# Will this change to a Trainium2 kernel pass its check?

The kernel runs 3 model parts in a row (unet, mamba780, pythia1b) on the 8 cores of one Trainium2 chip. It is written with Tile and Bass and kept as a source tree under src/, which a build step joins into one file. The check builds it, runs it in the instruction-level simulator with the race detector on, and compares the outputs with a reference. The source before the change passes.

## The change

~~~diff
--- a/src/mamba/prep.py
+++ b/src/mamba/prep.py
@@ -1,7 +1,8 @@
 from concourse import mybir
-from src.common.norm import rsqrt
+from src.common.norm import rsqrt_act
+from src.common.tables import LOGS, preload
 from src.common.warm import busy
-from src.mamba.config import CH, EPS, OWN, POS
+from src.mamba.config import CH, OWN, POS
 from src.mamba.plan import G_A
 ALU = mybir.AluOpType
 ACT = mybir.ActivationFunctionType
@@ -11,6 +12,7 @@
     nc, a = k.nc, k.arena
     T, A, V = nc.tensor, nc.scalar, nc.vector
     y0, h, ss, rs, junk, col, res, ident = [a[f"y0.{i}"] for i in range(3)], *(a["ma." + n] for n in ("h", "ss", "rs", "junk", "col", "res")), a["ident"]
+    preload(k, LOGS)
     def squares(i):
         s.act.chain(A)
         s.act.up(A.activation(out=junk[:, 0:CUT], in_=y0[i][:, 0:CUT], func=ACT.Square, accum_out=ss[:, i, 0:1]))
@@ -50,26 +52,27 @@
     s.act.hold(V, squared)
     s.dve.chain(V)
     s.dve.up(V.tensor_reduce(out=rs[:, :], in_=ss[:, :, :], axis=mybir.AxisListType.X, op=ALU.add))
-    s.dve.hold(nc.gpsimd)
-    rsqrt(k, s, rs[:, :], rs[:, :], EPS, 1.0 / CH)
-    s.pool.owns(rs)
+    s.dve.hold(A)
+    rsqrt_act(k, s, rs[:, :], rs[:, :], 1.0 / CH)
+    s.act.owns(rs)
     keep(2)
     keep(3)
-    s.pe.hold(V, kept)
-    tail = a.half(RES)[:, 0:320].rearrange("p (c t) -> p c t", t=32)
-    s.dve.up(V.tensor_copy(out=res[:, 0:10, :], in_=tail[:, :, 8:32]))
-    s.dve.up(V.tensor_copy(out=res[:, 10:12, :], in_=tail[:, 0:2, 8:32]))
+    def residual():
+        s.pe.hold(V, kept)
+        tail = a.half(RES)[:, 0:320].rearrange("p (c t) -> p c t", t=32)
+        s.dve.up(V.tensor_copy(out=res[:, 0:10, :], in_=tail[:, :, 8:32]))
+        s.dve.up(V.tensor_copy(out=res[:, 10:12, :], in_=tail[:, 0:2, 8:32]))
     s.dve.owns(res, junk, ss)
     for c in (s.pe, s.act, s.dve):
         c.owns(*y0)
     s.pe.owns(ident)
     s.act.owns(col, junk, ss)
     s.dve.owns(col)
-    return [ready[c] for c in range(OWN)]
+    return [ready[c] for c in range(OWN)], residual
 def scale(k, s):
     nc, a = k.nc, k.arena
     V, T, dg, rs = nc.vector, nc.tensor, a["ma.dg"], a["ma.rs"]
-    s.pool.hold(V)
+    s.act.hold(V)
     for i in range(3):
         n = s.dve.up(V.tensor_scalar(out=dg[:, i, :], in0=a["eye"][:, :], scalar1=rs[:, i : i + 1], scalar2=None, op0=ALU.mult))
     s.dve.hold(T, n)
--- a/src/mamba/project.py
+++ b/src/mamba/project.py
@@ -70,7 +70,7 @@
             for head in (2 * m, 2 * m + 1):
                 decay.spread(k, s, head, ready, spent)
         gated, faded, zs, turned = {}, {}, [], {}
-        tiles = prep.run(k, s)
+        tiles, residual = prep.run(k, s)
         preload(k, SOFTPLUS)
         matmuls(wu, 128 * PUT, tiles)
         projected = decay.project(k, s)
@@ -82,6 +82,7 @@
         keep()
         scale(x[:, 0, :])
         ready = split()
+        residual()
         convolve(PUT, True)
         scale(x[:, 1, :])
         matmuls(wu, 0)
~~~

## Review

This look opens src/mamba/prep.py as it stands before the change: which engine touches rs, res, y0 and the half RES, and where do the waits stand?

~~~text
$ cat -n src/mamba/prep.py | sed -n '1,80p'
1	from concourse import mybir
2	from src.common.norm import rsqrt
3	from src.common.warm import busy
4	from src.mamba.config import CH, EPS, OWN, POS
5	from src.mamba.plan import G_A
6	ALU = mybir.AluOpType
7	ACT = mybir.ActivationFunctionType
8	RES, SCALE = 5, 6
9	CUT = 768
10	def run(k, s):
11	    nc, a = k.nc, k.arena
12	    T, A, V = nc.tensor, nc.scalar, nc.vector
13	    y0, h, ss, rs, junk, col, res, ident = [a[f"y0.{i}"] for i in range(3)], *(a["ma." + n] for n in ("h", "ss", "rs", "junk", "col", "res")), a["ident"]
14	    def squares(i):
15	        s.act.chain(A)
16	        s.act.up(A.activation(out=junk[:, 0:CUT], in_=y0[i][:, 0:CUT], func=ACT.Square, accum_out=ss[:, i, 0:1]))
17	        s.act.chain(A)
18	        s.act.up(A.activation(out=junk[:, 0:256], in_=y0[i][:, 0:256], func=ACT.Square, accum_out=ss[:, i, 1:2]))
19	        x = y0[i][:, CUT:1280]
20	        s.dve.chain(V)
21	        s.dve.up(V.scalar_tensor_tensor(out=junk[:, CUT:1280], in0=x, scalar=1.0, in1=x, op0=ALU.mult, op1=ALU.mult, accum_out=ss[:, i, 2:3]))
22	    for i in range(3):
23	        for c in range(10):
24	            at = 384 * (c % 2) + 128 * i
25	            ins = T.transpose(out=a.half(c // 2)[:, at : at + 128], in_=y0[i][:, 128 * c : 128 * c + 128], identity=ident[:, :])
26	        turned = s.pe.up(ins)
27	        if i < 2:
28	            busy(k, s, 3)
29	            squares(i)
30	    for c in range(10):
31	        ins = T.transpose(out=a.half(RES)[:, 32 * c : 32 * c + 32], in_=y0[2][96:128, 128 * c : 128 * c + 128], identity=ident[96:128, 96:128])
32	    kept, ready = s.pe.up(ins), {}
33	    busy(k, s, 2)
34	    squares(2)
35	    s.pe.hold(A, turned)
36	    s.pe.hold(V, turned)
37	    def keep(b):
38	        if b == 0:
39	            ready[0] = ready[1] = s.dve, s.dve.up(V.tensor_copy(out=h[:, 0:2, :], in_=a.half(0)[:, 0 : 2 * POS].rearrange("p (c t) -> p c t", t=POS)))
40	        for c in (2 * b, 2 * b + 1) if b else ():
41	            src, gain = a.half(b)[:, 384 * (c % 2) : 384 * (c % 2) + POS], col[:, G_A + c : G_A + c + 1]
42	            if b < 4:
43	                ready[c] = s.dve, s.dve.up(V.tensor_scalar(out=h[:, c, :], in0=src, scalar1=gain, scalar2=None, op0=ALU.mult))
44	            else:
45	                ready[c] = s.act, s.act.up(A.activation(out=h[:, c, :], in_=src, func=ACT.Copy, scale=gain))
46	    squared = s.act.n
47	    keep(4)
48	    keep(0)
49	    keep(1)
50	    s.act.hold(V, squared)
51	    s.dve.chain(V)
52	    s.dve.up(V.tensor_reduce(out=rs[:, :], in_=ss[:, :, :], axis=mybir.AxisListType.X, op=ALU.add))
53	    s.dve.hold(nc.gpsimd)
54	    rsqrt(k, s, rs[:, :], rs[:, :], EPS, 1.0 / CH)
55	    s.pool.owns(rs)
56	    keep(2)
57	    keep(3)
58	    s.pe.hold(V, kept)
59	    tail = a.half(RES)[:, 0:320].rearrange("p (c t) -> p c t", t=32)
60	    s.dve.up(V.tensor_copy(out=res[:, 0:10, :], in_=tail[:, :, 8:32]))
61	    s.dve.up(V.tensor_copy(out=res[:, 10:12, :], in_=tail[:, 0:2, 8:32]))
62	    s.dve.owns(res, junk, ss)
63	    for c in (s.pe, s.act, s.dve):
64	        c.owns(*y0)
65	    s.pe.owns(ident)
66	    s.act.owns(col, junk, ss)
67	    s.dve.owns(col)
68	    return [ready[c] for c in range(OWN)]
69	def scale(k, s):
70	    nc, a = k.nc, k.arena
71	    V, T, dg, rs = nc.vector, nc.tensor, a["ma.dg"], a["ma.rs"]
72	    s.pool.hold(V)
73	    for i in range(3):
74	        n = s.dve.up(V.tensor_scalar(out=dg[:, i, :], in0=a["eye"][:, :], scalar1=rs[:, i : i + 1], scalar2=None, op0=ALU.mult))
75	    s.dve.hold(T, n)
76	    for i in range(3):
77	        ins = T.matmul(a.bank[SCALE][:, 128 * i : 128 * i + 128], lhsT=a["ones32"][:, :], rhs=dg[:, i, :], start=True, stop=True)
78	    n = s.pe.up(ins)
79	    def evacuate():
80	        s.pe.hold(V, n)
~~~

This look opens src/mamba/project.py: what runs after prep.run, and which waits depend on the vector counts?

~~~text
$ cat -n src/mamba/project.py | sed -n '1,80p'
1	from concourse import mybir
2	from src.common.pe import group
3	from src.common.tables import EXP, SILU, SOFTPLUS, preload
4	from src.mamba import decay, mix, plan, prep
5	from src.mamba.config import GET, OWN, POS, PUT, TAPS, VAL
6	ALU = mybir.AluOpType
7	ACT = mybir.ActivationFunctionType
8	PROJ, FIRST = (0, 1), 7
9	SLOT = {PUT: 1, GET: 2, 0: 0}
10	def run(k):
11	    nc, a = k.nc, k.arena
12	    T, A, V, col = nc.tensor, nc.scalar, nc.vector, a["ma.col"]
13	    h, wu, wz, R, x, acc, uc, sg, link, fade, diag, up = (a["ma." + n] for n in ("h", "wu", "wz", "R", "x", "acc", "uc", "sg", "link", "fade", "diag", "up"))
14	    with k.sections.open("ma.project") as s:
15	        banks, freed, mixed, soft, spent = [], [], {}, {}, []
16	        def matmuls(w, at, tiles=None):
17	            n = len(banks)
18	            bank = a.bank[PROJ[n % 2] if n else FIRST]
19	            if n >= 2:
20	                s.dve.hold(T, freed[n - 2])
21	            for c in range(OWN):
22	                if tiles:
23	                    line, count = tiles[c]
24	                    line.hold(T, count)
25	                ins = T.matmul(bank[:, 0:POS], lhsT=w[:, c, at : at + 128], rhs=h[:, c, :], start=c == 0, stop=c == OWN - 1)
26	            banks.append((bank[:, 0:POS], s.pe.up(ins)))
27	        def scale(out):
28	            bank, n = banks[len(freed)]
29	            s.pe.hold(V, n)
30	            freed.append(s.dve.up(V.tensor_tensor(out=out, in0=bank, in1=R[:, :], op=ALU.mult)))
31	        def convolve(m, scaled=False):
32	            u, out, tap = x[:, len(mixed) % 2, :], acc[:, SLOT[m], :], lambda j: col[:, plan.tap(m, j) : plan.tap(m, j) + 1]
33	            if not scaled:
34	                s.dve.hold(V, list(mixed.values())[-2])
35	                scale(u)
36	            s.dve.hold(V, freed[len(mixed)])
37	            s.dve.up(V.tensor_scalar(out=out, in0=u, scalar1=tap(3), scalar2=None, op0=ALU.mult))
38	            for back in (1, 2, 3):
39	                s.dve.chain(V)
40	                mixed[m] = s.dve.up(V.scalar_tensor_tensor(out=out[:, back:], in0=u[:, 0 : POS - back], scalar=tap(3 - back), in1=out[:, back:], op0=ALU.mult, op1=ALU.add))
41	        def convolve_pe(m, bank):
42	            s.dve.hold(T, freed[2 + m])
43	            at = TAPS * (m - 1)
44	            turned[m] = bank[:, 0:POS], s.pe.up(group(T, bank[:, 0:POS], ((diag[:, at + j, :], up[:, m - 1, j : j + POS]) for j in range(TAPS))))
45	        def soften(m):
46	            if m in turned:
47	                src, n = turned[m]
48	                s.pe.hold(A, n)
49	            else:
50	                src = acc[:, SLOT[m], :]
51	                s.dve.hold(A, mixed[m])
52	            soft[m] = s.act.up(A.activation(out=uc[:, m, :], in_=src, func=ACT.Silu))
53	        def gates(m):
54	            s.dve.hold(A, zs[m])
55	            gated[m] = s.act.up(A.activation(out=sg[:, m, :], in_=sg[:, m, :], func=ACT.Silu))
56	        def links():
57	            s.act.hold(T, soft[GET])
58	            b0, b1 = a.bank[4], a.bank[5]
59	            s.act.hold(T, spent[-1])
60	            for i, out in enumerate((b0[:, 0:POS], b1[:, 0:256], b1[:, 256:384])):
61	                ins = T.matmul(out, lhsT=uc[:, PUT, 128 * i : 128 * i + 128], rhs=uc[:, GET, 128 * i : POS], start=True, stop=True)
62	            s.pe.hold(A, s.pe.up(ins))
63	            s.act.up(A.copy(out=link[:, 0:384], in_=b0[:, 0:384]))
64	            s.act.up(A.copy(out=link[:, 384:768], in_=b1[:, 0:384]))
65	            return s.act.n
66	        def fades(m):
67	            for head in (2 * m, 2 * m + 1):
68	                faded[head] = s.dve.up(V.tensor_tensor(out=fade[:, head, :], in0=fade[:, head, :], in1=link[:, :], op=ALU.mult))
69	        def spread(m):
70	            for head in (2 * m, 2 * m + 1):
71	                decay.spread(k, s, head, ready, spent)
72	        gated, faded, zs, turned = {}, {}, [], {}
73	        tiles = prep.run(k, s)
74	        preload(k, SOFTPLUS)
75	        matmuls(wu, 128 * PUT, tiles)
76	        projected = decay.project(k, s)
77	        keep = prep.scale(k, s)
78	        ready = decay.steps(k, s, projected)
79	        preload(k, EXP)
80	        split = decay.turn(k, s, decay.sums(k, s, ready))
~~~

The diff swaps rsqrt for rsqrt_act and drops EPS from the arguments. This look opens src/common/norm.py: how do both helpers compute the root, on which engine, and with which bias?

~~~text
$ cat -n src/common/norm.py | sed -n '1,80p'
1	from concourse import mybir
2	ALU = mybir.AluOpType
3	ACT = mybir.ActivationFunctionType
4	def rsqrt(k, s, out, src, eps, scale=None):
5	    P = k.nc.gpsimd
6	    n, w = out.shape[0], out.free_size()
7	    first, op = (0.0, ALU.max) if scale is None else (scale, ALU.mult)
8	    s.pool.up(P.tensor_scalar(out=out, in0=src, scalar1=first, scalar2=eps, op0=op, op1=ALU.add))
9	    s.pool.chain(P)
10	    power = k.arena["power"]
11	    s.pool.owns(power)
12	    return s.pool.up(P.tensor_tensor(out=out, in0=out, in1=power[0:n, 0:w], op=ALU.pow))
13	def rsqrt_act(k, s, out, src, scale):
14	    A, eps = k.nc.scalar, k.arena["eps5"]
15	    s.act.up(A.activation(out=out, in_=src, func=ACT.Ln, bias=eps[0 : out.shape[0], :], scale=scale))
16	    s.act.chain(A)
17	    s.act.owns(eps)
18	    return s.act.up(A.activation(out=out, in_=out, func=ACT.Exp, scale=-0.5))
~~~

The three files show prep and both root helpers; line 80 of src/mamba/project.py is the last printed, so the residual call was not reached. This look reads on from there: what lies between prep.run and residual()? The hazards are half RES overwritten before the late copies, rs ordering from scalar to vector, and eps5 contents and lifetime.

~~~text
$ cat -n src/mamba/project.py | sed -n '78,150p'
78	        ready = decay.steps(k, s, projected)
79	        preload(k, EXP)
80	        split = decay.turn(k, s, decay.sums(k, s, ready))
81	        matmuls(wu, 128 * GET)
82	        keep()
83	        scale(x[:, 0, :])
84	        ready = split()
85	        convolve(PUT, True)
86	        scale(x[:, 1, :])
87	        matmuls(wu, 0)
88	        spread(0)
89	        convolve(GET, True)
90	        matmuls(wu, 128)
91	        spread(1)
92	        convolve(0)
93	        matmuls(wu, 256)
94	        s.pe.done(wu)
95	        spread(2)
96	        scale(up[:, 0, 3 : 3 + POS])
97	        scale(up[:, 1, 3 : 3 + POS])
98	        preload(k, SILU)
99	        soften(PUT)
100	        soften(GET)
101	        matmuls(wz, 0)
102	        matmuls(wz, 128)
103	        linked = links()
104	        convolve_pe(1, a.bank[3])
105	        soften(0)
106	        soften(1)
107	        s.act.hold(T, linked)
108	        convolve_pe(2, a.bank[5])
109	        scale(sg[:, 0, :])
110	        zs.append(freed[-1])
111	        s.act.hold(V, linked)
112	        mix.turn(k, s, 0, soft, faded, fades)
113	        soften(2)
114	        scale(sg[:, 1, :])
115	        zs.append(freed[-1])
116	        mix.turn(k, s, 1, soft, faded, fades)
117	        matmuls(wz, 256)
118	        s.pe.done(wz, h)
119	        mix.heads(k, s, 0, faded)
120	        mix.turn(k, s, 2, soft, faded, fades)
121	        mix.heads(k, s, 1, faded)
122	        scale(sg[:, 2, :])
123	        zs.append(freed[-1])
124	        for m in range(VAL):
125	            gates(m)
126	        mix.heads(k, s, 2, faded)
127	        for m in range(VAL):
128	            mix.gate(k, s, m, gated)
129	        s.dve.owns(up)
130	        s.pe.owns(diag, up, a["ma.wdt"], a["ones"], a["ones32"], a["upto"], a["eye"], a["sel"], a["mask"], a["ident"])
131	        s.act.owns(col)
132	        s.dve.owns(a["ma.na"], a["ma.per"], a["ma.rs"], a["ma.skip"], a["eye"], R, x, link, col)
133	        s.act.owns(link)
134	        s.all_own(acc, uc, sg, fade, *(a["ma." + n] for n in ("dt", "dta", "d3", "dg", "nrun", "R3", "run", "lo", "vd", "y", "y2", "yg")), *a.bank)
~~~

Lines 73 to 85 show decay.project, prep.scale, decay.steps, decay.sums, decay.turn, keep, scale and split before residual(). This look opens src/mamba/decay.py: which banks does each of them write on the tensor engine, and in particular does any write reach half 5 before the late copies?

~~~text
$ cat -n src/mamba/decay.py | sed -n '1,80p'
1	from concourse import mybir
2	from src.common.pe import group
3	from src.common.pe import turn as turn_tiles
4	from src.mamba.config import OWN, POS, SEG
5	ALU = mybir.AluOpType
6	ACT = mybir.ActivationFunctionType
7	DT, COL, ROW = 2, 3, 2
8	PAIRS = ((4, 5), (6, 7))
9	def project(k, s):
10	    a, T = k.arena, k.nc.tensor
11	    for i in range(3):
12	        ins = group(T, a.bank[DT][:, 6 * i : 6 * i + 6], ((a["ma.h"][:, c, 128 * i : 128 * i + 128], a["ma.wdt"][:, c, :]) for c in range(OWN)))
13	    return s.pe.up(ins)
14	def steps(k, s, projected):
15	    nc, a = k.nc, k.arena
16	    V, dt, dta = nc.vector, a["ma.dt"], a["ma.dta"]
17	    bank, flat = a.bank[DT], dt[:, :, :].rearrange("p i h -> p (i h)")
18	    s.pe.hold(V, projected)
19	    for i in range(3):
20	        s.dve.up(V.scalar_tensor_tensor(out=dt[:, i, :], in0=bank[:, 6 * i : 6 * i + 6], scalar=a["ma.rs"][:, i : i + 1], in1=a["ma.per"][:, 12:18], op0=ALU.mult, op1=ALU.add))
21	    s.dve.hold(nc.scalar)
22	    s.act.hold(V, s.act.up(nc.scalar.activation(out=flat, in_=flat, func=ACT.Softplus)))
23	    rate, d3 = a["ma.na"][:, :].unsqueeze(1).to_broadcast([128, 3, 6]), a["ma.d3"]
24	    s.dve.up(V.tensor_tensor(out=dta[:, :, :], in0=dt[:, :, :], in1=rate, op=ALU.mult))
25	    s.dve.chain(V)
26	    for term in range(3):
27	        ready = s.dve.up(V.tensor_copy(out=d3[:, :, 6 * term : 6 * term + 6], in_=dta[:, :, :]))
28	        s.dve.chain(V)
29	        if term < 2:
30	            s.dve.up(V.tensor_tensor(out=dta[:, :, :], in0=dta[:, :, :], in1=d3[:, :, 6 * term : 6 * term + 6], op=ALU.subtract))
31	            s.dve.chain(V)
32	    return ready
33	def sums(k, s, ready):
34	    nc, a = k.nc, k.arena
35	    T, V, d3, upto, nrun, col = nc.tensor, nc.vector, a["ma.d3"], a["upto"], a["ma.nrun"], a.bank[COL]
36	    s.dve.hold(T, ready)
37	    for i in range(3):
38	        terms = ((upto if r == i else a["ones"], d3[:, r, 6 * term : 6 * term + 6]) for r in range(i + 1) for term in range(3))
39	        ins = group(T, col[:, 6 * i : 6 * i + 6], ((lhs[:, :], rhs) for lhs, rhs in terms))
40	    s.pe.hold(V, s.pe.up(ins))
41	    return s.dve.up(V.tensor_scalar_mul(nrun[:, :, :].rearrange("p i h -> p (i h)"), col[:, 0:18], -1.0))
42	def turn(k, s, ready):
43	    nc, a = k.nc, k.arena
44	    T, V, R3, row = nc.tensor, nc.vector, a["ma.R3"], a.bank[ROW]
45	    s.dve.hold(T, ready)
46	    n = s.pe.up(turn_tiles(T, row, (a["ma.nrun"][:, i, :] for i in range(3)), a["eye"][:, :]))
47	    rest, lo, minus = a["ma.run"], a["ma.lo"], row[0:6, 0:POS]
48	    def split():
49	        s.pe.hold(V, n)
50	        s.dve.up(V.tensor_scalar_mul(R3[0:6, :], minus, -1.0))
51	        s.dve.chain(V)
52	        s.dve.up(V.scalar_tensor_tensor(out=rest[:, :], in0=minus, scalar=-1.0, in1=R3[0:6, :], op0=ALU.mult, op1=ALU.subtract))
53	        s.dve.chain(V)
54	        s.dve.up(V.tensor_copy(out=lo[:, :], in_=rest[:, :]))
55	        s.dve.chain(V)
56	        s.dve.up(V.tensor_copy(out=R3[32:38, :], in_=lo[:, :]))
57	        return s.dve.up(V.tensor_tensor(out=R3[64:70, :], in0=rest[:, :], in1=lo[:, :], op=ALU.subtract))
58	    return split
59	def spread(k, s, h, ready, spent):
60	    nc, a = k.nc, k.arena
61	    T, A, R3, sel = nc.tensor, nc.scalar, a["ma.R3"], a["sel"]
62	    s.dve.hold(T, ready)
63	    if h >= 2:
64	        s.act.hold(T, spent[h - 2])
65	    banks = [a.bank[b] for b in PAIRS[h % 2]]
66	    marks = []
67	    for i in range(3):
68	        n, out = POS - 128 * i, banks[0][:, 0:POS] if i == 0 else banks[1][:, 256 * (i - 1) : 256 * (i - 1) + POS - 128 * i]
69	        T.matmul(out, lhsT=sel[:, h, :], rhs=R3[:, 128 * i : POS], start=True, stop=False)
70	        ins = T.matmul(out[:, 0:128], lhsT=a["ident"][:, :], rhs=a["mask"][:, :], start=False, stop=True)
71	        if i != 1:
72	            marks.append(s.pe.up(ins))
73	    for i in range(3):
74	        s.pe.hold(A, marks[min(i, 1)])
75	        src = banks[0][:, 0:POS] if i == 0 else banks[1][:, 256 * (i - 1) : 256 * (i - 1) + POS - 128 * i]
76	        n = s.act.up(A.activation(out=a["ma.fade"][:, h, SEG[i] : SEG[i + 1]], in_=src, func=ACT.Exp, bias=a["ma.nrun"][:, i, h : h + 1], scale=1.0))
77	    spent.append(n)
~~~

Decay shows a candidate: head 0 in spread uses banks 4 and 5 (PAIRS, line 8) after waiting only for the count split returns, while residual() is emitted after split. The sums and turn steps use banks 2 and 3. This look asks how half and bank are defined, and where eps5 and power are set up.

~~~text
$ grep -rnE 'def half|\.half\b|def bank|\bbank =|\.bank =|eps5|"power"|class |def hold|def chain|def owns|def up\b|def done|def all_own' src
src/mamba/mix.py:9:    T, V, uc, vd, dt, half = nc.tensor, nc.vector, a["ma.uc"], a["ma.vd"], a["ma.dt"], a.half(TURN[m % 2])
src/mamba/tail.py:33:    bank = a.bank[SUM]
src/mamba/project.py:18:            bank = a.bank[PROJ[n % 2] if n else FIRST]
src/mamba/rows.py:14:        bank = a.bank[BANKS[at % RING]]
src/mamba/rows.py:29:    V, tot, parts, half, total = nc.vector, a["ma.tot"], a["ma.parts"], a["ma.half"], a["ma.total"]
src/mamba/plan.py:27:    a.pack("u", 32768, ("ma.half", [128, 4, 576], BF16), ("ma.total", [128, 576], F32))
src/mamba/prep.py:25:            ins = T.transpose(out=a.half(c // 2)[:, at : at + 128], in_=y0[i][:, 128 * c : 128 * c + 128], identity=ident[:, :])
src/mamba/prep.py:31:        ins = T.transpose(out=a.half(RES)[:, 32 * c : 32 * c + 32], in_=y0[2][96:128, 128 * c : 128 * c + 128], identity=ident[96:128, 96:128])
src/mamba/prep.py:39:            ready[0] = ready[1] = s.dve, s.dve.up(V.tensor_copy(out=h[:, 0:2, :], in_=a.half(0)[:, 0 : 2 * POS].rearrange("p (c t) -> p c t", t=POS)))
src/mamba/prep.py:41:            src, gain = a.half(b)[:, 384 * (c % 2) : 384 * (c % 2) + POS], col[:, G_A + c : G_A + c + 1]
src/mamba/prep.py:59:    tail = a.half(RES)[:, 0:320].rearrange("p (c t) -> p c t", t=32)
src/pythia/norm.py:13:    bank = a.bank[SUMS]
src/pythia/mlp.py:12:    bank = a.bank[HID]
src/pythia/setup.py:39:            g, half = 3 * part + n, a.half(bank)
src/pythia/finish.py:17:            half = a.half(TURN[h])
src/pythia/attend.py:39:        half = a.half(TURN)[:, 0:B]
src/pythia/load.py:22:def up(k, ins):
src/common/norm.py:10:    power = k.arena["power"]
src/common/norm.py:14:    A, eps = k.nc.scalar, k.arena["eps5"]
src/common/kit.py:5:class Kit:
src/common/arena.py:26:class Arena:
src/common/arena.py:31:        self.bank = [nc.alloc_psum_tensor(f"bank{i}", [128, 512], F32) for i in range(BANKS)]
src/common/arena.py:42:    def half(self, i):
src/common/stream.py:3:class Stream:
src/common/order.py:6:class Count:
src/common/order.py:9:    def up(self, ins, by=1):
src/common/order.py:13:    def hold(self, engine, n=None):
src/common/order.py:17:    def owns(self, *tensors):
src/common/order.py:19:    def done(self, *tensors):
src/common/order.py:21:    def chain(self, engine):
src/common/order.py:23:class Section:
src/common/order.py:29:    def all_own(self, *tensors):
src/common/order.py:33:class Sections:
src/common/consts.py:10:    ("power", [128, 8], F32),
src/common/consts.py:11:    ("eps5", [128, 1], F32),
src/common/consts.py:31:        up(pool.memset(a["power"][:, :], -0.5))
src/common/consts.py:32:        up(pool.memset(a["eps5"][:, :], 1e-5))
src/common/consts.py:40:        s.pool.owns(ident, ones, gmix, a["power"], a["eps5"], a["blank"])
src/common/columns.py:3:    half = a.half(bank)
src/unet/norm.py:9:class Rows:
(51 lines in all)
~~~

The grep places half at line 42 of src/common/arena.py, Count and Section in src/common/order.py, and eps5 as a memset of 1e-5 in src/common/consts.py. This look opens arena.py: is half(5) the same memory as bank[5]?

~~~text
$ cat -n src/common/arena.py | sed -n '1,75p'
1	from concourse import mybir
2	BF16 = mybir.dt.bfloat16
3	F32 = mybir.dt.float32
4	SIZE = {BF16: 2, F32: 4}
5	ZONES = {}
6	_cursor = 0
7	for _name, _bytes in (
8	    ("const", 6656),
9	    ("vec", 4608),
10	    ("keep", 12544),
11	    ("w1", 33792),
12	    ("w2", 9376),
13	    ("w3", 32768),
14	    ("kv", 24576),
15	    ("u", 88448),
16	):
17	    ZONES[_name] = (_cursor, _bytes)
18	    _cursor += _bytes
19	TOTAL = _cursor
20	BANKS = 8
21	def bytes_of(shape, dtype):
22	    n = SIZE[dtype]
23	    for d in shape[1:]:
24	        n *= d
25	    return (n + 31) // 32 * 32
26	class Arena:
27	    def __init__(self, nc):
28	        self.nc, self.t = nc, {}
29	        nc.alloc_sbuf_tensor("arena", [128, TOTAL], mybir.dt.uint8)
30	        self.base = nc.sbuf_base - TOTAL
31	        self.bank = [nc.alloc_psum_tensor(f"bank{i}", [128, 512], F32) for i in range(BANKS)]
32	    def pack(self, zone, start, *rows):
33	        first, room = ZONES[zone]
34	        for name, shape, dtype in rows:
35	            assert name not in self.t, name
36	            self.t[name] = self.nc.alloc_sbuf_tensor_at(name.replace(".", "_"), list(shape), dtype, offset=self.base + first + start)
37	            start += bytes_of(shape, dtype)
38	            assert start <= room, f"{name} ends at {start} of {room} bytes in zone {zone}"
39	        return start
40	    def __getitem__(self, name):
41	        return self.t[name]
42	    def half(self, i):
43	        return self.bank[i][:, :].bitcast(BF16)
~~~

The class list shows that Count and Section live in src/common/order.py. This look reads that file: what exactly do hold, up, chain and owns emit, and is any ordering added automatically for a bank shared by two engines within one section?

~~~text
$ cat -n src/common/order.py | sed -n '1,80p'
1	from contextlib import contextmanager
2	SETS = 6
3	LINES = ("pe", "act", "dve", "pool", "aux")
4	def views(tensors):
5	    return [t[:] for t in {t.name: t for t in tensors}.values()]
6	class Count:
7	    def __init__(self, tc, name):
8	        self.sem, self.n, self.tensors, self.early = tc.alloc_semaphore(name), 0, [], {}
9	    def up(self, ins, by=1):
10	        ins.then_inc(self.sem, by)
11	        self.n += by
12	        return self.n
13	    def hold(self, engine, n=None):
14	        n = self.n if n is None else n
15	        if n > 0:
16	            engine.wait_ge(self.sem, n)
17	    def owns(self, *tensors):
18	        self.tensors += tensors
19	    def done(self, *tensors):
20	        self.early.setdefault(self.n, []).extend(tensors)
21	    def chain(self, engine):
22	        self.hold(engine)
23	class Section:
24	    def __init__(self, counts):
25	        for c in counts:
26	            c.n, c.tensors, c.early = 0, [], {}
27	        self.pe, self.act, self.dve, self.pool, self.aux = counts
28	        self.rows, self.values, self.sums = [], [], []
29	    def all_own(self, *tensors):
30	        for c in (self.pe, self.act, self.dve, self.pool, self.aux):
31	            if c.n:
32	                c.owns(*tensors)
33	class Sections:
34	    def __init__(self, tc):
35	        self.tc, self.turn = tc, 0
36	        self.sets = [[Count(tc, f"{line}{i}") for line in LINES] for i in range(SETS)]
37	    @contextmanager
38	    def open(self, name):
39	        counts = self.sets[self.turn % SETS]
40	        self.turn += 1
41	        done, s, nc = {}, Section(counts), self.tc.nc
42	        with self.tc.tile_critical(name=name, done=done):
43	            yield s
44	            for c, engine in zip(counts, (nc.tensor, nc.scalar, nc.vector, nc.gpsimd)):
45	                if c.n in c.early and c.tensors:
46	                    c.hold(engine)
47	                    c.up(engine.nop())
48	            for c in counts:
49	                for n, tensors in sorted({**c.early, **({c.n: c.early.get(c.n, []) + c.tensors} if c.n else {})}.items()):
50	                    done[(c.sem, n)] = views(tensors)
~~~

Half 5 is bank 5 in bf16 view (arena.py line 43), and hold is a bare wait_ge with no implicit ordering (order.py line 16). The tensor wait in spread counts only up to split's return. This look asks whether the simulator's race detector uses ordering or time, and on which unit.

~~~text
$ grep -rnE 'race detect|race_detect|RaceDetect|happens.before|vector clock' docs
(library or docs, not printed)
~~~

The docs grep pointed to memories/02-psum.md, lines 189 and 206, on PSUM collisions. This look reads around those psum lines: does the detector judge by missing order, by bytes, or by bank and quadrant?

~~~text
$ cat -n docs/trainium-docs/memories/02-psum.md | sed -n '180,215p'
(library or docs, not printed)
~~~

Lines 189 and 206 of 02-psum.md show that unordered accesses by two engines to one bank quadrant are reported whatever the bytes. The arithmetic of the root is still unchecked. This look asks which value EPS has in src, against the 1e-5 written to eps5, and where EPS is used.

~~~text
$ grep -rnE 'EPS\b|\bPOS\b *[=,]' src/mamba
src/mamba/mix.py:3:from src.mamba.config import POS, SEG, VAL
src/mamba/config.py:1:POS, CH, INNER = 384, 1536, 3072
src/mamba/config.py:10:EPS = 1e-5
src/mamba/tail.py:6:from src.mamba.config import INNER, POS, TAIL, VAL
src/mamba/decay.py:4:from src.mamba.config import OWN, POS, SEG
src/mamba/project.py:5:from src.mamba.config import GET, OWN, POS, PUT, TAPS, VAL
src/mamba/plan.py:2:from src.mamba.config import IN, MINE, POS, VAL
src/mamba/prep.py:4:from src.mamba.config import CH, EPS, OWN, POS
src/mamba/prep.py:54:    rsqrt(k, s, rs[:, :], rs[:, :], EPS, 1.0 / CH)
~~~

EPS is 1e-5 (config.py line 10), equal to eps5. The open point is bank 5. Does the check report an unordered vector read of bank 5 against the head 0 matmuls?

## Verdict

1. The change moves the rs root from gpsimd to the scalar engine and defers the two vector copies from half(5) into res until after split().
2. rs: the scalar engine now waits for the vector reduction; scale has the vector engine wait for the act count. In norm.py the scalar engine chains Ln before Exp. The rs ordering is closed, without a cycle. eps5 is 1e-5 (consts.py 32), as is EPS (config.py 10), and is owned by act. The eps5 hazard is closed.
3. Bank 5: half(i) is bank[i] in a bf16 view (arena.py 43). prep.py 31 writes bytes 0 to 640; 10 blocks of 32 columns, 2 bytes each. spread, head 0, takes banks 4 and 5 (decay.py 8, 65) and writes bank 5 from column 0.
4. Before: the copies stood in prep.run, ahead of split on the vector engine, so the tensor wait on split's count (decay.py 62) covered them.
5. Now: ready is split's count, taken before residual(). The copies raise the vector count above it. matmuls(wu, 0) waits only for freed[0], earlier still; the head 0 case has no spent wait; hold is a bare wait_ge (order.py 16). The wait on freed[1] in matmuls(wu, 128) comes after spread(0). Nothing orders the copies and the matmuls.
6. The detector reports unordered accesses of two engines to one bank quadrant (02-psum.md 206). This risk weighs most, and it likely fires.

Forecast: data race.

## The check

~~~text
tile_stack_unet_mamba780_pythia1b.py: 45 modules, 1952 lines
E   concourse.bass_interp.WorkerRaceCondition: Worker process crashed during simulation: 1 (exit code 1), 2 (exit code 1), 3 (exit code 1), 4 (exit code 1), 5 (exit code 1), 6 (exit code 1), 7 (exit code 1), 8 (exit code 1)
E   Worker 1 raised bass_rust.PsumBankConflict: PSUM bank conflict (core 0): PE WRITE(bank5) and the earlier DVE READ(bank5) both use PSUM bank 5, partitions 0-31, and nothing orders them: the earlier instruction is DVE instruction #223 and engine PE is only synchronized with DVE instructions through #221. Two engines may not access one 2048-byte PSUM bank within the same 32-partition quadrant at the same time, reads included and whether or not their bytes overlap (here partitions 0-127 on DVE and 0-127 on PE): the bank is one single-ported RAM per partition and the hardware does not arbitrate. On trn2 the NEFF runs to completion and NRT reports TRAINIUM_NC_ERROR_TYPE_PSUM_COLLISION (NRT_EXEC_COMPLETED_WITH_ERR, code 1004), a colliding read can return corrupted data and a colliding Activation or DVE write is mostly dropped; measured for every pairing of a PE write, an Activation read or write and a DVE read or write in one block, clean across quadrants and across banks. Order the two with a semaphore wait, or put them on different banks. (neuron-cc's scheduler fences such pairs, in a
E   Prior Instruction I-2174 : DVE TensorCopy out=[dt.bfloat16@timed_kernel/ma_res_240_set+240:[[288, 128], [1, 48]]] in=[dt.bfloat16@bank5_set+8:[[1024, 128], [32, 2], [1, 24]]]  update:S[dve0]++1 layer=timed_kernel
E   Current Instruction I-2199 :  PE Matmult out=[dt.float32@bank5_set:[[512, 128], [1, 256]]] in=[dt.bfloat16@timed_kernel/ma_R3_230_set+128:[[384, 96], [1, 256]], dt.bfloat16@timed_kernel/sel_116_set:[[768, 96], [1, 128]]] start_tensor_calc=True stop_tensor_calc=False tile_size=(128, 128) tile_position=(0, 0)  layer=timed_kernel
E   Prior READ AP: PhysicalAccessPattern(ap=[[1024, 128], [32, 2], [1, 24]], offset=8, dtype=dt.bfloat16, dynamic_ap_info=None, memref='bank5', memsetref='bank5_set', shape_register=None, bass_ap=None)
E   Current WRITE AP: PhysicalAccessPattern(ap=[[512, 128], [1, 256]], offset=0, dtype=dt.float32, dynamic_ap_info=None, memref='bank5', memsetref='bank5_set', shape_register=None, bass_ap=None)
E   Prior Instruction Traceback:
E     File "test_sim_stack_unet_mamba780_pythia1b.py", line 1161, in test_tile_stack_unet_mamba780_pythia1b
E       _rtest()
E     File "test_sim_stack_unet_mamba780_pythia1b.py", line 867, in test_tile_stack_unet_mamba780_pythia1b
E       _ret = tile_stack_unet_mamba780_pythia1b_kernel(tc, ins, outs)
E     File "src/main.py:16, in tile_stack_unet_mamba780_pythia1b_kernel
E       schedule__run(tc, ins, outs)
E     File "src/schedule.py:69, in schedule__run
E       mamba_layer__body(k)
E     File "src/mamba/layer.py:9, in mamba_layer__body
E       mamba_project__run(k)
E     File "src/mamba/project.py:85, in mamba_project__run
E       residual()
E     File "src/mamba/prep.py:64, in residual
E       s.dve.up(V.tensor_copy(out=res[:, 10:12, :], in_=tail[:, 0:2, 8:32]))
E   Current Instruction Traceback:
E     File "test_sim_stack_unet_mamba780_pythia1b.py", line 1161, in test_tile_stack_unet_mamba780_pythia1b
E       _rtest()
E     File "test_sim_stack_unet_mamba780_pythia1b.py", line 867, in test_tile_stack_unet_mamba780_pythia1b
E       _ret = tile_stack_unet_mamba780_pythia1b_kernel(tc, ins, outs)
E     File "src/main.py:16, in tile_stack_unet_mamba780_pythia1b_kernel
E       schedule__run(tc, ins, outs)
E     File "src/schedule.py:69, in schedule__run
E       mamba_layer__body(k)
E     File "src/mamba/layer.py:9, in mamba_layer__body
E       mamba_project__run(k)
E     File "src/mamba/project.py:89, in mamba_project__run
E       spread(0)
E     File "src/mamba/project.py:71, in spread
E       mamba_decay__spread(k, s, head, ready, spent)
E     File "src/mamba/decay.py:69, in mamba_decay__spread
E       T.matmul(out, lhsT=sel[:, h, :], rhs=R3[:, 128 * i : mamba_config__POS], start=True, stop=False)
E   (The other workers' errors are in this exception's `raised`, and on stderr.)
1 failed
~~~

## Finding the cause

The run answered the question: the detector reports a PE write of bank 5 in spread(0) against the earlier DVE read in residual(), synchronized through DVE instruction 221 while the read is 223. With the copies emitted ahead of split, does the existing wait on split's count order them and does the check pass?

The message names PsumBankConflict on bank 5: the DVE copy at src/mamba/prep.py line 64 (instruction 223) and the PE matmul at src/mamba/decay.py line 69, head 0, second block. PE is synchronized with DVE through instruction 221. spread waits with s.dve.hold(T, ready), and ready is the count that split() returned in src/mamba/project.py line 84. The change added residual() on line 85, so its two copies raise the DVE count after ready was taken. The tensor engine can therefore write bank 5 while the copies still read the transposed residual there. In the old source the copies stood in prep.run, before split. Emitting residual() before split() keeps the copies deferred past keep and the first scale, and puts both under ready, since the vector queue is in order.

~~~diff
--- a/src/mamba/project.py
+++ b/src/mamba/project.py
@@ -81,8 +81,8 @@
         matmuls(wu, 128 * GET)
         keep()
         scale(x[:, 0, :])
+        residual()
         ready = split()
-        residual()
         convolve(PUT, True)
         scale(x[:, 1, :])
         matmuls(wu, 0)
~~~

The bank 5 conflict likely disappears, because the count awaited by spread now comes after both residual copies. The rs path on the scalar engine is already ordered by its two waits, so the check likely passes on the 8 cores.

~~~text
tile_stack_unet_mamba780_pythia1b.py: 45 modules, 1952 lines
Relative error of output 0 in the simulator: 3.822e-03
Relative error of output 1 in the simulator: 5.809e-03
Relative error of output 2 in the simulator: 6.598e-03
1 passed
~~~

The fix was run again with one part left out at a time (lines of the changed kernel):
- src/mamba/project.py:84: needed; without it: E   concourse._compat.FailWithoutRetryException: tile_critical(done=...) section critical_1959_ma.project (traced at src/common/order.py:42): no instruction of the body reads or writes timed_kernel/ma
- src/mamba/project.py:85: needed; without it: E   concourse.bass_interp.WorkerRaceCondition: Worker process crashed during simulation: 1 (exit code 1), 2 (exit code 1), 3 (exit code 1), 4 (exit code 1), 5 (exit code 1), 6 (exit code 1), 7 (exit c

## Why

In src/mamba/project.py the change emitted residual() after ready = split(). Its two vector copies read bank 5 through half(RES) into ma.res and raise the dve count above ready. In src/mamba/decay.py, spread for head 0 has the tensor engine wait for ready and then write bank 5. The run raised PsumBankConflict: the earlier DVE read was instruction 223, and PE was synchronized with DVE only through 221. With residual() moved before split(), and the root still on the scalar engine, the check passed.

In these sources, the head 0 write of bank 5 raced when the residual copies came after the dve count that spread awaits, and held when they came before it, in prep.run originally or just ahead of split() in the passing version.

Read before the verdict: src/mamba/prep.py:1-80, src/mamba/project.py:1-80, src/common/norm.py:1-80, src/mamba/project.py:78-150, src/mamba/decay.py:1-80, src/common/arena.py:1-75, src/common/order.py:1-80, docs/trainium-docs/memories/02-psum.md:180-215.
